# Will this change to a Trainium2 kernel pass its check?

The kernel runs 3 model parts in a row (sdxl, openelm, qwen317) on the 8 cores of one Trainium2 chip. It is written with Tile and Bass and kept as a source tree under src/, which a build step joins into one file. The check builds it, runs it in the instruction-level simulator with the race detector on, and compares the outputs with a reference. The source before the change passes.

## The change

~~~diff
--- a/src/common/fold.py
+++ b/src/common/fold.py
@@ -11,16 +11,15 @@
     for b in range(2):
         inst = s.pe.eng.matmul(pair[:, b, 0:320], s.k.t["lanes2"][:, :], row[:, 320 * b:320 * b + 320], start=alone, stop=alone)
     return s.pe.did(inst)
-def project(s, pair, lhs, w, steps, first=True, last=True):
+def project(s, pair, lhs, w, steps, first=True, last=True, banks=range(2)):
     pe, counts = s.pe, []
-    for b in range(2):
+    for b in banks:
         for i in steps:
             for c in range(2):
                 col = 640 * c + 320 * b
                 inst = pe.eng.matmul(pair[64 * c:64 * c + 64, b, 0:320], lhs(i), w(i)[:, col:col + 320],
                                      start=first and i == steps[0], stop=last and i == steps[-1])
-        if last:
-            counts.append(pe.did(inst))
+        counts.append(pe.did(inst))
     return counts
 PIECES = ((0, 3), (3, 5))
 def layer_norm(s, pair, n, gain, bias, xg, xn, st, small, stage, eps, ahead=None, beside=None):
--- a/src/schedule.py
+++ b/src/schedule.py
@@ -32,36 +32,37 @@
             send_next()
             with section(k, "sums") as s:
                 consts.make_sums(s)
-        stream.go("gate0", sent=["opS0", "opS1a", "opS1b", "ckvS"])
+        stream.go("gate0", "gate1", sent=["opS0", "opS1a", "opS1b", "ckvS"])
         cross_kv.halves(k)
         rows.first(k)
         cross.exchange_rows(k)
         cross.run(k)
-        stream.go("gate1", "up0", sent=["h2Sa", "h2Sb"])
+        stream.go("up0", "up1", sent=["h2Sa", "h2Sb"])
         cross.exchange_sums(k)
+        stream.go("down0", sent=["coS0", "coS1"])
         rows.last(k)
         ffn.gather(k)
         setup.burst(k, "small_tables", k.pool, tables.small_loads(k))
-        stream.go("up1", "down0", "down1", "e_qkv", "e_wo0", "e_wo1", "e_wo2", sent=["h3Sab"])
+        stream.go("down1", "e_qkv", "e_wo0", "e_wo1", "e_wo2", "e_gate", sent=["h3Sab"])
         ffn.run(k)
         ffn.exchange(k)
         hand_over.finish(k)
-        stream.go("e_gate", "e_up", *q("gate", 0, 2), sent=["rsS0", "rsS1", "rsS2", "rsS3a", "rsS3b"])
+        stream.go("e_up", *q("gate", 0, 4), sent=["rsS0", "rsS1", "rsS2", "rsS3a", "rsS3b"])
         with e_qkv.exchange(k):
             hand_over.run(k)
-        stream.go("e_down", *q("gate", 2, 4), sent=["e_kvS"])
+        stream.go("e_down", *q("gate", 4, 6), sent=["e_kvS"])
         hand_over.send_out(k)
         e_attn.run(k)
         e_ffn.gather(k)
-        stream.go(*q("gate", 4, 8), *q("up", 0, 5), sent=["e_hS"])
+        stream.go(*q("gate", 6, 8), *q("up", 0, 5), sent=["e_hS"])
         hand_over.store_out(k)
         with e_ffn.exchange(k):
             e_ffn.run(k)
-        stream.go(*q("up", 5, 8), *q("down", 0, 1), sent=["e_rsS0", "e_rsS1a", "e_rsS1b"])
+        stream.go(*q("up", 5, 8), sent=["e_rsS0", "e_rsS1a", "e_rsS1b"])
         q_intake.run(k)
         q_ffn.gather(k)
         q_intake.send_out(k)
-        stream.go(*q("down", 1, 4), sent=["q_hS"])
+        stream.go(*q("down", 0, 4), sent=["q_hS"])
         q_intake.store_out(k)
         q_ffn.run(k)
         q_ffn.exchange(k)
--- a/src/sdxl/cross.py
+++ b/src/sdxl/cross.py
@@ -15,100 +15,114 @@
         inst = pe.eng.transpose(view[:, i, :], t["ckH"][:, 128 * i:128 * i + 128], t["ident"][:, :])
     n = pe.did(inst)
     warm(s, 6, "rows")
-    return lambda: act.take(pe, n, t["ckT"][:], view)
+    return lambda: s.ready(act, act.take(pe, n, t["ckT"][:], view), s.k.pair[3])
 class Groups:
     def __init__(self, s):
         self.s, st = s, s.k.t["stc"]
         self.nmax, self.tot, self.inv = st[:, 0:10], st[:, 10:20], st[:, 20:30]
-        self.scored, self.exps = {}, {}
+        self.ps, self.at, self.found, self.exps, self.mixed = {}, {}, {}, {}, {}
     def blocks(self, g):
         side, first, n = GROUPS[g]
         return slice(BLOCKS * side + first, BLOCKS * side + first + n)
-    def rows(self, side, kk):
-        c, j = kk // 5, kk % 5
-        return self.s.k.t[("h2S", "h2R")[side] + "ab"[j // 3]][:, c, j % 3, :]
+    def cells(self, name, g):
+        return [self.s.k.t[name][:, b, :] for b in range(self.blocks(g).start, self.blocks(g).stop)]
     def queries(self, g, lane):
         s, t, (side, first, n) = self.s, self.s.k.t, GROUPS[g]
         ps = t.bank("cross", "queries", g).rearrange("p (b n) -> p b n", b=8)
+        rows = lambda kk: t[("h2S", "h2R")[side] + "ab"[kk % 5 // 3]][:, kk // 5, kk % 5 % 3, :]
         for b in range(n):
             for kk in TILES:
                 col = 128 * (first + b)
-                inst = s.pe.eng.matmul(ps[:, b, :], t["s_wcq"][:, kk, col:col + 128], self.rows(side, kk), start=kk == TILES[0], stop=kk == TILES[-1])
+                inst = s.pe.eng.matmul(ps[:, b, :], t["s_wcq"][:, kk, col:col + 128], rows(kk), start=kk == TILES[0], stop=kk == TILES[-1])
         return lane, lane.take(s.pe, s.pe.did(inst), t["cqT"][:, self.blocks(g), :], ps[:, 0:n, :], SCALE)
     def scores(self, g, ready):
         s, t, (_, first, n) = self.s, self.s.k.t, GROUPS[g]
         s.pe.wait(*ready)
-        ps, at = t.bank("cross", "scores", g).rearrange("p (b n) -> p b n", b=4), self.blocks(g).start
-        for b in range(n):
+        ps = self.ps[g] = t.bank("cross", "scores", g).rearrange("p (b n) -> p b n", b=4)[:, 0:n, :]
+        for b, query in enumerate(self.cells("cqT", g)):
             for p in range(2):
                 rows = slice(64 * p, 64 * p + 64)
-                inst = s.pe.eng.matmul(ps[rows, b, :], t["cqT"][rows, at + b, :], t["ckT"][rows, first + b, :], start=True, stop=True)
-        self.scored[g] = ps, s.pe.did(inst)
-    def softmax(self, g):
-        t, (_, _, n), cols = self.s.k.t, GROUPS[g], self.blocks(g)
-        ps, m = self.scored[g]
-        m = minus_max(self.s, m, ps[:, 0:n, :], self.nmax[:, cols])
-        self.exps[g] = exponentials(self.s, m, [ps[:, b, :] for b in range(n)], [t["cP"][:, b, :] for b in range(cols.start, cols.stop)],
-                                    self.nmax[:, cols], self.tot[:, cols])
+                inst = s.pe.eng.matmul(ps[rows, b, :], query[rows], t["ckT"][rows, first + b, :], start=True, stop=True)
+        self.at[g] = s.pe.did(inst)
+    def maxima(self, g):
+        self.found[g] = minus_max(self.s, self.at[g], self.ps[g], self.nmax[:, self.blocks(g)])
+    def exponentials(self, g):
+        cols, n = self.blocks(g), GROUPS[g][2]
+        self.exps[g] = exponentials(self.s, self.found[g], [self.ps[g][:, b, :] for b in range(n)], self.cells("cP", g), self.nmax[:, cols], self.tot[:, cols])
     def normalize(self, g):
-        t, cols = self.s.k.t, self.blocks(g)
-        return self.s.dve, divide(self.s, self.exps[g], [t["cP"][:, b, :] for b in range(cols.start, cols.stop)], self.tot[:, cols], self.inv[:, cols])
-    def turn(self, g, ready, lane):
-        s, t, n, cols = self.s, self.s.k.t, GROUPS[g][2], self.blocks(g)
+        cols = self.blocks(g)
+        return self.s.dve, divide(self.s, self.exps[g], self.cells("cP", g), self.tot[:, cols], self.inv[:, cols])
+    def turn(self, g, ready):
+        s, n = self.s, GROUPS[g][2]
         s.pe.wait(*ready)
-        pt = t.bank("cross", "turned", g).bitcast(BF16).rearrange("p (b n) -> p b n", b=8)
-        for b in range(n):
-            inst = s.pe.eng.transpose(pt[:, b, :], t["cP"][:, cols.start + b, :], t["ident"][:, :])
-        return lane, lane.take(s.pe, s.pe.did(inst), t["cPT"][:, cols, :], pt[:, 0:n, :])
+        self.ps[g] = s.k.t.bank("cross", "turned", g).bitcast(BF16).rearrange("p (b n) -> p b n", b=8)[:, 0:n, :]
+        for b, cell in enumerate(self.cells("cP", g)):
+            inst = s.pe.eng.transpose(self.ps[g][:, b, :], cell, s.k.t["ident"][:, :])
+        self.at[g] = s.pe.did(inst)
+    def put(self, g, lane):
+        return lane, lane.take(self.s.pe, self.at[g], self.s.k.t["cPT"][:, self.blocks(g), :], self.ps[g])
     def mix(self, g, ready, lane):
-        s, t, (_, first, n), cols = self.s, self.s.k.t, GROUPS[g], self.blocks(g)
+        s, t, (_, first, n), bank = self.s, self.s.k.t, GROUPS[g], g % 2
         s.pe.wait(*ready)
+        if bank in self.mixed:
+            s.pe.wait(*self.mixed[bank])
         mp = t.bank("cross", "mixed", g).rearrange("p (b n) -> p b n", b=8)
-        for b in range(n):
+        for b, cell in enumerate(self.cells("cPT", g)):
             for p in range(2):
                 col = 128 * (first + b) + 64 * p
-                inst = s.pe.eng.matmul(mp[64 * p:64 * p + 64, b, :], t["cvH"][:, col:col + 64], t["cPT"][:, cols.start + b, 64 * p:64 * p + 64], start=True, stop=True)
-        return lane, lane.take(s.pe, s.pe.did(inst), t["cmT"][:, cols, :], mp[:, 0:n, :])
+                inst = s.pe.eng.matmul(mp[64 * p:64 * p + 64, b, :], t["cvH"][:, col:col + 64], cell[:, 64 * p:64 * p + 64], start=True, stop=True)
+        self.mixed[bank] = lane, lane.take(s.pe, s.pe.did(inst), t["cmT"][:, self.blocks(g), :], mp[:, 0:n, :])
+        return self.mixed[bank]
 def attend(s):
     t, pe, act, dve, g = s.k.t, s.pe, s.act, s.dve, Groups(s)
-    own, theirs = t.pair_of("cross", "next"), t.pair_of("cross", "theirs")
     q = [g.queries(0, act), g.queries(1, dve)]
     s.ready(pe, pe.n, t["h2Sa"], t["h2Sb"])
     g.scores(0, q[0])
-    g.softmax(0)
-    g.scores(1, q[1])
-    g.softmax(1)
+    g.maxima(0)
+    g.exponentials(0)
     q += g.queries(2, dve), g.queries(3, dve)
     s.ready(pe, pe.n, t["s_wcq"])
+    for i in (2, 3, 1):
+        g.scores(i, q[i])
+    warm(s, 2, "cross")
     for i in (2, 3):
-        g.scores(i, q[i])
-        g.softmax(i)
-    pe.wait(act, g.exps[0])
-    warm(s, 2, "cross")
-    normed = {i: g.normalize(i) for i in (0, 2, 3)}
-    put = {2: g.turn(2, normed[2], act), 3: g.turn(3, normed[3], dve)}
-    normed[1] = g.normalize(1)
-    mixed = g.mix(2, put[2], act), g.mix(3, put[3], dve)
-    put |= {0: g.turn(0, normed[0], act), 1: g.turn(1, normed[1], dve)}
-    mix, w = (lambda i: t["cmT"][:, i, :]), (lambda i: t["s_wco"][:, i % BLOCKS, :])
-    for each in mixed:
+        g.maxima(i)
+        g.exponentials(i)
+    g.turn(0, g.normalize(0))
+    warm(s, 1, "cross")
+    g.maxima(1)
+    g.exponentials(1)
+    for i in (2, 3):
+        g.turn(i, g.normalize(i))
+    put = {2: g.put(2, dve), 3: g.put(3, act)}
+    theirs = g.mix(2, put[2], dve), g.mix(3, put[3], act)
+    put[0] = g.put(0, act)
+    normed = g.normalize(1)
+    pair, mix, w = t.pair_of("cross", "theirs"), (lambda i: t["cmT"][:, i, :]), (lambda i: t["s_wco"][:, i % BLOCKS, :])
+    for each in theirs:
         pe.wait(*each)
-    counts = project(s, theirs, mix, w, range(BLOCKS, 2 * BLOCKS))
-    for b, lane in enumerate((act, dve)):
-        out = t[f"coS{b}"]
-        s.ready(lane, lane.take(pe, counts[b], out[:], theirs[:, b, 0:320]), out)
-    for i in range(2):
-        pe.wait(*mixed[i])
-    for each in [g.mix(0, put[0], act), g.mix(1, put[1], dve)]:
+    def send(b, lane):
+        n = project(s, pair, mix, w, range(BLOCKS, 2 * BLOCKS), banks=(b,))[0]
+        s.ready(lane, lane.take(pe, n, t[f"coS{b}"][:], pair[:, b, 0:320]), t[f"coS{b}"])
+    send(0, act)
+    g.turn(1, normed)
+    put[1] = g.put(1, dve)
+    own = [g.mix(0, put[0], act)]
+    send(1, dve)
+    own.append(g.mix(1, put[1], act))
+    for each in own:
         pe.wait(*each)
-    project(s, own, mix, w, range(BLOCKS), first=False, last=False)
+    project(s, t.pair_of("cross", "next"), mix, w, range(BLOCKS), first=False, last=False)
 def run(k):
+    t, others = k.t, (k.pair[0], k.pair[1], k.pair[3])
     with section(k, "cross") as s:
+        s.early(s.act, t["cqT"][:, 0, 0:1], t["cP"][:, 0, 0:1], t["stc"][:, 10:11])
+        s.early(s.dve, t["cqT"][:, 3, 0:1], t["stc"][:, 0:1])
         attend(s)
         s.finished(s.pe, "h2Ra", "h2Rb", "ckT", "cqT", "cP", "cPT", "cmT", "cvH", "s_wco", "ident", *k.pair)
         s.seal(s.act, s.dve)
-        s.finished(s.act, "stc", "cP", "cPT", "cmT", "cqT", "epsc", *k.pair)
-        s.finished(s.dve, "stc", "cP", "cPT", "cmT", "cqT", *k.pair)
+        s.finished(s.act, "stc", "cP", "cPT", "cmT", "cqT", "epsc", *others)
+        s.finished(s.dve, "stc", "cP", "cPT", "cmT", "cqT", *others)
 def exchange_rows(k):
     to_sibling(k, [(k.t["h2R" + x], k.t["h2S" + x]) for x in "ab"])
 def exchange_sums(k):
--- a/src/sdxl/ffn.py
+++ b/src/sdxl/ffn.py
@@ -24,7 +24,7 @@
                        first=steps[0] == order[0], last=steps[-1] == order[-1])
         if n:
             out[i] = q, ps, n
-    ahead = 0
+    ahead = 8 - HIDDEN
     for steps in ROWS_SENT[:-1]:
         for i in range(HIDDEN):
             product(gates, t["s_wg"], i, steps)
--- a/src/sdxl/plan.py
+++ b/src/sdxl/plan.py
@@ -6,8 +6,8 @@
              ("out0", (5, 7, 6), ("product", "spare")), ("out1", (0, 1, 3, 2), ("scores", "turned")), ("idle", (4,), ("mixed",))],
     "rows": [("sums", (0, 1), ()), ("spread", (2, 3, 4, 5), ()), ("vectors", (7,), ()), ("small", (2,), ("spread",)),
              ("turned", (3, 2), ("spread", "small")), ("keys_turned", (7,), ("vectors",)), ("next", (4, 5), ("spread",)), ("spare", (6,), ())],
-    "cross": [("next", (4, 5), ()), ("queries", (6, 7, 6, 7), ()), ("scores", (0, 1, 2, 3), ()), ("spare", (0,), ("scores",)),
-              ("turned", (0, 1, 2, 3), ("scores", "spare")), ("mixed", (6, 7, 6, 7), ("queries",)), ("theirs", (2, 3), ("turned",))],
+    "cross": [("next", (4, 5), ()), ("queries", (6, 7, 6, 7), ()), ("scores", (0, 1, 2, 3), ()), ("spare", (7,), ("queries",)),
+              ("turned", (0, 1, 2, 3), ("scores",)), ("mixed", (6, 7, 6, 7), ("queries", "spare")), ("theirs", (2, 3), ("turned",))],
     "ffn": [("spare", (7,), ()), ("ring", tuple(range(8)), ("spare",))],
     "sum": [("sums", (6, 7), ()), ("spare", (4,), ())],
 }
@@ -24,12 +24,12 @@
     ("s_wg", 0, [128, 10, 640], BF16, "s_mix", "s_ffn"),
     ("s_wu", 12800, [128, 10, 640], BF16, "s_mix", "s_ffn"),
     ("s_wdn", 111360, [128, 5, 1280], BF16, "s_mix", "s_ffn"),
-    ("stl", 132352, [128, 20], F32, "s_rows", "s_rows"),
+    ("stl", 105088, [128, 20], F32, "s_rows", "s_rows"),
     ("resid", 133376, [128, 640], F32, "s_oproj", "end"),
     ("rows6", 166912, [2, 6, 640], BF16, "setup", "s_rows"),
     ("row_down", 135936, [2, 640], BF16, "setup", "e_in"),
     ("norm4", 161792, [128, 4, 640], BF16, "s_rows", "s_rows"),
-    ("xg", 199680, [128, 640], F32, "s_rows", "s_rows"),
+    ("xg", 105472, [128, 640], F32, "s_rows", "s_rows"),
     *((f"opR{m}", 37120 + 2560 * m, [128, 1280], BF16, "s_self", "s_oproj") for m in range(2)),
     ("ckR", 141312, [128, 8, 160], BF16, "s_self", "s_rows"),
     ("cvR", 143872, [128, 8, 160], BF16, "s_self", "s_rows"),
@@ -55,18 +55,18 @@
     ("mem", 111360, [128, 2048], BF16, "setup", "s_self"),
     ("memT", 115456, [128, 16, 128], BF16, "s_self", "s_self"),
     ("ckvS", 146432, [128, 320], BF16, "s_self", "s_mix"),
-    ("ckT", 179712, [128, 5, 128], BF16, "s_rows", "s_rows"),
-    ("c_xn", 182272, [128, 640], BF16, "s_rows", "s_rows"),
+    ("ckT", 92160 + 1280, [128, 5, 128], BF16, "s_rows", "s_rows"),
+    ("c_xn", 94720, [128, 640], BF16, "s_rows", "s_rows"),
     *((f"{n}H", 90880 + 1280 * i, [128, 640], BF16, "s_oproj", "s_rows") for i, n in enumerate(("ck", "cv"))),
     *((f"h2{x}a", 85760 + 1280 * i, [128, 2, 3, 64], BF16, "s_rows", "s_rows") for i, x in enumerate("SR")),
     *((f"h2{x}b", 86528 + 1280 * i, [128, 2, 2, 64], BF16, "s_rows", "s_rows") for i, x in enumerate("SR")),
     *((f"co{x}{b}", 88320 + 640 * (2 * i + b), [128, 320], BF16, "s_rows", "s_rows") for i, x in enumerate("SR") for b in range(2)),
-    ("cqT", 186112, [128, 10, 64], BF16, "s_rows", "s_rows"),
-    ("cmT", 187392, [128, 10, 64], BF16, "s_rows", "s_rows"),
-    ("cP", 194560, [128, 10, 128], BF16, "s_rows", "s_rows"),
-    ("cPT", 197120, [128, 10, 128], BF16, "s_rows", "s_rows"),
-    ("stc", 132864, [128, 32], F32, "s_rows", "s_rows"),
-    ("f_xn", 177152, [128, 640], BF16, "s_rows", "s_rows"),
+    ("cqT", 96000, [128, 10, 64], BF16, "s_rows", "s_rows"),
+    ("cmT", 97280, [128, 10, 64], BF16, "s_rows", "s_rows"),
+    ("cP", 98560, [128, 10, 128], BF16, "s_rows", "s_rows"),
+    ("cPT", 101120, [128, 10, 128], BF16, "s_rows", "s_rows"),
+    ("stc", 103680, [128, 32], F32, "s_rows", "s_rows"),
+    ("f_xn", 103808, [128, 640], BF16, "s_rows", "s_rows"),
     ("h3Sab", 139776, [128, 2, 3, 64], BF16, "s_rows", "s_ag"),
     ("h3Sc", 140544, [128, 2, 2, 64], BF16, "s_rows", "s_ag"),
     ("hid", 187392, [128, 5, 512], BF16, "s_ffn", "s_ffn"),
--- a/src/sdxl/rows.py
+++ b/src/sdxl/rows.py
@@ -47,16 +47,17 @@
         def ahead():
             add_partial(s, again, last=False)
             warm(s, 3, "rows")
+        s.ready(s.dve, copied, k.pair[3])
         norm(s, sums, n, 0, t["c_xn"], (t["h2Sa"], t["h2Sb"]), ahead=ahead, beside=lambda: cross.turn_keys(s, copied))
         s.finished(s.pe, "opR0", "opR1", "sumF", "xr", "turnX", "rows6", "lanes2", "ident", "pair2", "ckH", "c_xn", "stl", "vstage1", *k.pair)
         s.seal(s.act, s.dve)
-        s.finished(s.act, "stl", "epsc", "norm4", "ckT", *k.pair)
-        s.finished(s.dve, "norm4", "xg", "vecs1", "stl", "c_xn", *k.pair)
+        s.finished(s.act, "stl", "epsc", "norm4", "ckT", *k.pair[1:3])
+        s.finished(s.dve, "norm4", "xg", "vecs1", "stl", "c_xn", *k.pair[0:3])
 def last(k):
     t = k.t
     with section(k, "rows_end") as s:
         sums, counts = t.pair_of("rows", "next"), []
-        warm(s, 6, "rows")
+        warm(s, 2, "rows")
         for b in range(2):
             counts.append(s.pe.did(s.pe.eng.matmul(sums[:, b, 0:320], t["ident"][:, :], t[f"coR{b}"][:], start=False, stop=True)))
         norm(s, sums, counts, 1, t["f_xn"], (t["h3Sab"], t["h3Sc"]))
~~~

## Review

The diff moves many tiles of lifetime s_rows in src/sdxl/plan.py, for example ckT from 179712 to 93440 and xg from 199680 to 105472, and it rewrites the bank table of "cross". Which tiles lie at those bytes, and in which lifetimes, according to the layout in that file?

~~~text
$ cat -n src/sdxl/plan.py | sed -n '1,80p'
1	from src.common.arena import F32, BF16
2	BANKS = {
3	    "ln1": [("turned", (0, 1, 2), ()), ("vectors", (7,), ()), ("spare", (6,), ())],
4	    "qkv": [("spare", (6,), ()), ("k", (4, 5), ()), ("v", (7, 0), ()), ("q", (1, 2), ()), ("last", (3,), ()), ("mem", (4, 5), ("k",))],
5	    "attn": [("scores", (0, 1), ()), ("turned", (2, 3), ()), ("mixed", (4, 4, 4), ()), ("spare", (7,), ()), ("product", (6,), ()),
6	             ("out0", (5, 7, 6), ("product", "spare")), ("out1", (0, 1, 3, 2), ("scores", "turned")), ("idle", (4,), ("mixed",))],
7	    "rows": [("sums", (0, 1), ()), ("spread", (2, 3, 4, 5), ()), ("vectors", (7,), ()), ("small", (2,), ("spread",)),
8	             ("turned", (3, 2), ("spread", "small")), ("keys_turned", (7,), ("vectors",)), ("next", (4, 5), ("spread",)), ("spare", (6,), ())],
9	    "cross": [("next", (4, 5), ()), ("queries", (6, 7, 6, 7), ()), ("scores", (0, 1, 2, 3), ()), ("spare", (0,), ("scores",)),
10	              ("turned", (0, 1, 2, 3), ("scores", "spare")), ("mixed", (6, 7, 6, 7), ("queries",)), ("theirs", (2, 3), ("turned",))],
11	    "ffn": [("spare", (7,), ()), ("ring", tuple(range(8)), ("spare",))],
12	    "sum": [("sums", (6, 7), ()), ("spare", (4,), ())],
13	}
14	REGIONS = [
15	    ("s_wq", 0, [128, 10, 320], BF16, "setup", "s_self"),
16	    ("s_wk", 6400, [128, 10, 320], BF16, "setup", "s_self"),
17	    ("s_wv", 12800, [128, 10, 320], BF16, "setup", "s_self"),
18	    ("s_wckv", 19200, [128, 2, 16, 160], BF16, "setup", "s_self"),
19	    ("s_wo", 29440, [128, 3, 1280], BF16, "setup", "s_self"),
20	    ("opS0", 47360, [128, 1280], BF16, "s_self", "s_mix"),
21	    *((f"opS1{c}", 49920 + 1280 * i, [128, 640], BF16, "s_self", "s_mix") for i, c in enumerate("ab")),
22	    ("s_wcq", 60160, [128, 10, 640], BF16, "setup", "s_rows"),
23	    ("s_wco", 72960, [128, 5, 1280], BF16, "setup", "s_rows"),
24	    ("s_wg", 0, [128, 10, 640], BF16, "s_mix", "s_ffn"),
25	    ("s_wu", 12800, [128, 10, 640], BF16, "s_mix", "s_ffn"),
26	    ("s_wdn", 111360, [128, 5, 1280], BF16, "s_mix", "s_ffn"),
27	    ("stl", 132352, [128, 20], F32, "s_rows", "s_rows"),
28	    ("resid", 133376, [128, 640], F32, "s_oproj", "end"),
29	    ("rows6", 166912, [2, 6, 640], BF16, "setup", "s_rows"),
30	    ("row_down", 135936, [2, 640], BF16, "setup", "e_in"),
31	    ("norm4", 161792, [128, 4, 640], BF16, "s_rows", "s_rows"),
32	    ("xg", 199680, [128, 640], F32, "s_rows", "s_rows"),
33	    *((f"opR{m}", 37120 + 2560 * m, [128, 1280], BF16, "s_self", "s_oproj") for m in range(2)),
34	    ("ckR", 141312, [128, 8, 160], BF16, "s_self", "s_rows"),
35	    ("cvR", 143872, [128, 8, 160], BF16, "s_self", "s_rows"),
36	    ("h3Ra", 146432, [128, 8, 192], BF16, "s_ag", "s_ffn"),
37	    ("h3Rb", 149504, [128, 8, 192], BF16, "s_ag", "s_ffn"),
38	    ("h3Rc", 152576, [128, 8, 256], BF16, "s_ag", "s_ffn"),
39	    ("rsRa", 156672, [128, 3840], BF16, "s_rs", "e_in"),
40	    ("rsRb", 164352, [128, 1280], BF16, "s_rs", "e_in"),
41	    ("y0R", 166912, [128, 8, 640], BF16, "s_ffn", "end"),
42	    *((f"x{j}", 156672 + 2560 * j, [128, 1280], BF16, "setup", "s_self") for j in range(2)),
43	    *((f"xn{j}", 161792 + 2560 * j, [128, 1280], BF16, "s_self", "s_self") for j in range(2)),
44	    ("st1", 132608, [128, 64], F32, "s_self", "s_self"),
45	    ("st2", 132864, [128, 30], F32, "s_self", "s_self"),
46	    ("hT", 177152, [128, 10, 256], BF16, "s_self", "s_self"),
47	    *((name, a, [128, 2, 256], BF16, "s_self", "s_self") for name, a in (("qT", 187392), ("kTo", 188928), ("kTr", 190464))),
48	    *((name, a, [64, 256], BF16, "s_self", "s_self") for name, a in (("qT2", 188416), ("kTo2", 189952), ("kTr2", 191488))),
49	    ("vo", 192000, [128, 2, 320], BF16, "s_self", "s_self"),
50	    ("vr", 193280, [128, 2, 320], BF16, "s_self", "s_self"),
51	    ("P", 194560, [128, 4, 512], BF16, "s_self", "s_self"),
52	    ("PT", 198656, [128, 3, 4, 256], BF16, "s_self", "s_self"),
53	    ("mixS", 52480, [128, 3, 256], BF16, "setup", "s_self"),
54	    ("xr", 204800, [128, 640], BF16, "setup", "s_oproj"),
55	    ("mem", 111360, [128, 2048], BF16, "setup", "s_self"),
56	    ("memT", 115456, [128, 16, 128], BF16, "s_self", "s_self"),
57	    ("ckvS", 146432, [128, 320], BF16, "s_self", "s_mix"),
58	    ("ckT", 179712, [128, 5, 128], BF16, "s_rows", "s_rows"),
59	    ("c_xn", 182272, [128, 640], BF16, "s_rows", "s_rows"),
60	    *((f"{n}H", 90880 + 1280 * i, [128, 640], BF16, "s_oproj", "s_rows") for i, n in enumerate(("ck", "cv"))),
61	    *((f"h2{x}a", 85760 + 1280 * i, [128, 2, 3, 64], BF16, "s_rows", "s_rows") for i, x in enumerate("SR")),
62	    *((f"h2{x}b", 86528 + 1280 * i, [128, 2, 2, 64], BF16, "s_rows", "s_rows") for i, x in enumerate("SR")),
63	    *((f"co{x}{b}", 88320 + 640 * (2 * i + b), [128, 320], BF16, "s_rows", "s_rows") for i, x in enumerate("SR") for b in range(2)),
64	    ("cqT", 186112, [128, 10, 64], BF16, "s_rows", "s_rows"),
65	    ("cmT", 187392, [128, 10, 64], BF16, "s_rows", "s_rows"),
66	    ("cP", 194560, [128, 10, 128], BF16, "s_rows", "s_rows"),
67	    ("cPT", 197120, [128, 10, 128], BF16, "s_rows", "s_rows"),
68	    ("stc", 132864, [128, 32], F32, "s_rows", "s_rows"),
69	    ("f_xn", 177152, [128, 640], BF16, "s_rows", "s_rows"),
70	    ("h3Sab", 139776, [128, 2, 3, 64], BF16, "s_rows", "s_ag"),
71	    ("h3Sc", 140544, [128, 2, 2, 64], BF16, "s_rows", "s_ag"),
72	    ("hid", 187392, [128, 5, 512], BF16, "s_ffn", "s_ffn"),
73	    ("gel", 192512, [128, 2, 512], BF16, "s_ffn", "s_ffn"),
74	    *((f"rsS{m}", 194560 + 2560 * m, [128, 1280], BF16, "s_ffn", "s_rs") for m in range(3)),
75	    *((f"rsS3{c}", 202240 + 1280 * i, [128, 640], BF16, "s_ffn", "s_rs") for i, c in enumerate("ab")),
76	    ("y0", 204800, [128, 640], BF16, "e_in", "end"),
77	]
~~~

The diff puts the moved tiles between 93440 and 108032, with a gap from the end of stl at 105168 to xg at 105472; none of the other entries of that file lie there. The diff names e_qkv, e_gate and other streamed weights too: which other files place tiles by byte offset at these addresses, and with which lifetimes?

~~~text
$ grep -rnE '\("?[a-z_0-9A-Z{}"]+", [0-9]{2,6}.*\[|", a|REGIONS|e_gate|e_wo|"s_rows"|"s_mix"' src
src/sdxl/cross_kv.py:21:            inst = s.pe.eng.matmul(self.ps.rearrange("p (a n) -> p a n", a=2), t["memT"][:, kk, :], t["s_wckv"][:, :, kk, :], start=kk == 0, stop=kk == KT_MEM - 1)
src/sdxl/plan.py:14:REGIONS = [
src/sdxl/plan.py:16:    ("s_wk", 6400, [128, 10, 320], BF16, "setup", "s_self"),
src/sdxl/plan.py:17:    ("s_wv", 12800, [128, 10, 320], BF16, "setup", "s_self"),
src/sdxl/plan.py:18:    ("s_wckv", 19200, [128, 2, 16, 160], BF16, "setup", "s_self"),
src/sdxl/plan.py:19:    ("s_wo", 29440, [128, 3, 1280], BF16, "setup", "s_self"),
src/sdxl/plan.py:20:    ("opS0", 47360, [128, 1280], BF16, "s_self", "s_mix"),
src/sdxl/plan.py:21:    *((f"opS1{c}", 49920 + 1280 * i, [128, 640], BF16, "s_self", "s_mix") for i, c in enumerate("ab")),
src/sdxl/plan.py:22:    ("s_wcq", 60160, [128, 10, 640], BF16, "setup", "s_rows"),
src/sdxl/plan.py:23:    ("s_wco", 72960, [128, 5, 1280], BF16, "setup", "s_rows"),
src/sdxl/plan.py:24:    ("s_wg", 0, [128, 10, 640], BF16, "s_mix", "s_ffn"),
src/sdxl/plan.py:25:    ("s_wu", 12800, [128, 10, 640], BF16, "s_mix", "s_ffn"),
src/sdxl/plan.py:26:    ("s_wdn", 111360, [128, 5, 1280], BF16, "s_mix", "s_ffn"),
src/sdxl/plan.py:27:    ("stl", 132352, [128, 20], F32, "s_rows", "s_rows"),
src/sdxl/plan.py:28:    ("resid", 133376, [128, 640], F32, "s_oproj", "end"),
src/sdxl/plan.py:29:    ("rows6", 166912, [2, 6, 640], BF16, "setup", "s_rows"),
src/sdxl/plan.py:30:    ("row_down", 135936, [2, 640], BF16, "setup", "e_in"),
src/sdxl/plan.py:31:    ("norm4", 161792, [128, 4, 640], BF16, "s_rows", "s_rows"),
src/sdxl/plan.py:32:    ("xg", 199680, [128, 640], F32, "s_rows", "s_rows"),
src/sdxl/plan.py:33:    *((f"opR{m}", 37120 + 2560 * m, [128, 1280], BF16, "s_self", "s_oproj") for m in range(2)),
src/sdxl/plan.py:34:    ("ckR", 141312, [128, 8, 160], BF16, "s_self", "s_rows"),
src/sdxl/plan.py:35:    ("cvR", 143872, [128, 8, 160], BF16, "s_self", "s_rows"),
src/sdxl/plan.py:36:    ("h3Ra", 146432, [128, 8, 192], BF16, "s_ag", "s_ffn"),
src/sdxl/plan.py:37:    ("h3Rb", 149504, [128, 8, 192], BF16, "s_ag", "s_ffn"),
src/sdxl/plan.py:38:    ("h3Rc", 152576, [128, 8, 256], BF16, "s_ag", "s_ffn"),
src/sdxl/plan.py:39:    ("rsRa", 156672, [128, 3840], BF16, "s_rs", "e_in"),
src/sdxl/plan.py:40:    ("rsRb", 164352, [128, 1280], BF16, "s_rs", "e_in"),
src/sdxl/plan.py:41:    ("y0R", 166912, [128, 8, 640], BF16, "s_ffn", "end"),
src/sdxl/plan.py:42:    *((f"x{j}", 156672 + 2560 * j, [128, 1280], BF16, "setup", "s_self") for j in range(2)),
src/sdxl/plan.py:43:    *((f"xn{j}", 161792 + 2560 * j, [128, 1280], BF16, "s_self", "s_self") for j in range(2)),
src/sdxl/plan.py:44:    ("st1", 132608, [128, 64], F32, "s_self", "s_self"),
src/sdxl/plan.py:45:    ("st2", 132864, [128, 30], F32, "s_self", "s_self"),
src/sdxl/plan.py:46:    ("hT", 177152, [128, 10, 256], BF16, "s_self", "s_self"),
src/sdxl/plan.py:49:    ("vo", 192000, [128, 2, 320], BF16, "s_self", "s_self"),
src/sdxl/plan.py:50:    ("vr", 193280, [128, 2, 320], BF16, "s_self", "s_self"),
src/sdxl/plan.py:51:    ("P", 194560, [128, 4, 512], BF16, "s_self", "s_self"),
src/sdxl/plan.py:52:    ("PT", 198656, [128, 3, 4, 256], BF16, "s_self", "s_self"),
src/sdxl/plan.py:53:    ("mixS", 52480, [128, 3, 256], BF16, "setup", "s_self"),
src/sdxl/plan.py:54:    ("xr", 204800, [128, 640], BF16, "setup", "s_oproj"),
src/sdxl/plan.py:55:    ("mem", 111360, [128, 2048], BF16, "setup", "s_self"),
(144 lines in all)
~~~

The 40 lines printed stop inside src/sdxl/plan.py, so other placing files stay unseen. Open hazards: shared bytes, first writes to the new tiles, banks, and weight order. The diff adds s.early and more s.ready calls: where are early, ready, finished, seal, take, pair_of, section and stream.go defined?

~~~text
$ grep -rnE 'def (early|ready|finished|seal|take|did|wait|pair_of|bank|section|go|warm|minus_max|exponentials|divide|send_next|to_sibling|norm|fits|q|halves|make_sums)\(|^REGIONS|^class |import .*REGIONS' src
src/sdxl/cross_kv.py:14:class Products:
src/sdxl/cross_kv.py:18:    def go(self, n):
src/sdxl/cross_kv.py:25:    def take(self):
src/sdxl/cross_kv.py:32:def halves(k):
src/sdxl/cross.py:19:class Groups:
src/sdxl/attn.py:11:class Heads:
src/sdxl/rows.py:7:def norm(s, sums, n, i, xn, pieces, **shadow):
src/sdxl/plan.py:14:REGIONS = [
src/qwen317/plan.py:7:REGIONS = [
src/schedule.py:15:def q(what, a, b):
src/common/warm.py:1:def warm(s, n, stage, use="spare", cut=1):
src/common/arena.py:5:class Arena:
src/common/arena.py:21:    def bank(self, stage, use, i=0):
src/common/arena.py:23:    def pair_of(self, stage, use, i=0):
src/common/banks.py:1:class Banks:
src/common/banks.py:5:    def take(self):
src/common/stream.py:11:class Stream:
src/common/stream.py:26:    def go(self, *steps, sent=()):
src/common/order.py:3:class Lane:
src/common/order.py:9:    def did(self, inst):
src/common/order.py:13:    def wait(self, lane, n=None):
src/common/order.py:24:    def take(self, pe, n, out, src, scale=None):
src/common/order.py:27:class Section:
src/common/order.py:33:    def ready(self, lane, n, *tensors):
src/common/order.py:35:    def finished(self, lane, *tensors):
src/common/order.py:37:    def early(self, lane, *parts):
src/common/order.py:48:    def seal(self, *lanes):
src/common/order.py:58:def section(k, name):
src/common/consts.py:13:REGIONS = [
src/common/consts.py:63:def make_sums(s):
src/common/fold.py:4:def halves(ap):
src/common/exchange.py:20:        def send_next():
src/common/exchange.py:38:def to_sibling(k, pairs, own=None):
src/common/softmax.py:2:def minus_max(s, n, ps, out):
src/common/softmax.py:5:def exponentials(s, n, ps, P, nmax, tot):
src/common/softmax.py:10:def divide(s, n, P, tot, inv):
src/common/kernel.py:7:class Kernel:
src/openelm/plan.py:10:REGIONS = [
src/build.py:43:class Module:
~~~

The last grep pointed to src/common/order.py, lines 3 to 58, for Lane, ready, finished, early, seal and section, and to src/common/arena.py for banks. What does a lane wait for, and what do ready, finished and early do with the parts handed to them?

~~~text
$ cat -n src/common/order.py | sed -n '1,75p'
1	from contextlib import contextmanager
2	from concourse import mybir
3	class Lane:
4	    def __init__(self, name, eng, sem):
5	        self.name, self.eng, self.sem = name, eng, sem
6	        self.start()
7	    def start(self):
8	        self.n, self.seen = 0, {}
9	    def did(self, inst):
10	        inst.then_inc(self.sem, 1)
11	        self.n += 1
12	        return self.n
13	    def wait(self, lane, n=None):
14	        n = lane.n if n is None else n
15	        if self.seen.get(lane.name, 0) < n:
16	            self.eng.wait_ge(lane.sem, n)
17	            self.seen[lane.name] = n
18	    def copy(self, out, src, scale=None):
19	        if self.name == "act":
20	            return self.did(self.eng.copy(out, src) if scale is None else self.eng.activation(out, src, mybir.ActivationFunctionType.Copy, scale=scale))
21	        if scale is None:
22	            return self.did(self.eng.tensor_copy(out, src))
23	        return self.did(self.eng.tensor_scalar(out=out, in0=src, scalar1=scale, scalar2=None, op0=mybir.AluOpType.mult))
24	    def take(self, pe, n, out, src, scale=None):
25	        self.wait(pe, n)
26	        return self.copy(out, src, scale)
27	class Section:
28	    def __init__(self, k, done):
29	        self.k, self.done, self.last, self.sealed = k, done, [], []
30	        self.pe, self.act, self.dve, self.pool = (k.lanes[n] for n in ("pe", "act", "dve", "pool"))
31	        for lane in k.lanes.values():
32	            lane.start()
33	    def ready(self, lane, n, *tensors):
34	        self.done.setdefault((lane.sem, n), []).extend(t[:] for t in tensors)
35	    def finished(self, lane, *tensors):
36	        self.last.append((lane, [self.k.t[t] if isinstance(t, str) else t for t in tensors]))
37	    def early(self, lane, *parts):
38	        for part in parts:
39	            if lane.name == "act":
40	                lane.did(lane.eng.copy(part, self.k.t["epsc"][0:part.shape[0], 0:1]))
41	            else:
42	                lane.did(lane.eng.memset(part, 0.0))
43	        lane.wait(lane)
44	    def touch(self, bank, *tensors):
45	        for t in tensors:
46	            col = self.k.t[t][:, 0, 0:1]
47	            self.pe.eng.matmul(bank[0:1, 0:1], col, col, start=True, stop=True)
48	    def seal(self, *lanes):
49	        self.sealed += lanes
50	    def close(self):
51	        for lane in self.sealed:
52	            mark = self.k.t["seal_" + lane.name]
53	            lane.did(lane.eng.copy(mark[:], self.k.t["epsc"][0:1, 0:1]) if lane.name == "act" else lane.eng.memset(mark[:], 0.0))
54	            self.finished(lane, mark)
55	        for lane, tensors in self.last:
56	            self.ready(lane, lane.n, *tensors)
57	@contextmanager
58	def section(k, name):
59	    done = {}
60	    with k.tc.tile_critical(name=name, done=done):
61	        s = Section(k, done)
62	        yield s
63	        s.close()
~~~

Lane.take waits for one PE count, ready files tensors under a (semaphore, count) pair, and early does one small write per part, then waits for its own lane. The grep pointed to src/common/arena.py, lines 21 and 23, for bank and pair_of: which banks form k.pair[3], and how is a bank's handover between stage uses checked?

~~~text
$ cat -n src/common/arena.py | sed -n '1,60p'
1	from concourse import mybir
2	F32, BF16 = mybir.dt.float32, mybir.dt.bfloat16
3	SLAB = 212480
4	SIZE = {F32: 4, BF16: 2}
5	class Arena:
6	    def __init__(self, nc, steps):
7	        self.nc, self.steps, self.regions, self.at, self.uses = nc, steps, [], {}, {}
8	        slab = nc.alloc_sbuf_tensor("arena", [128, SLAB // 4], F32)
9	        self.base = nc.lookup_mloc(slab).addr
10	        self.pair = [nc.alloc_psum_tensor(f"pair{i}", [128, 2, 512], F32) for i in range(4)]
11	    def plan_banks(self, table):
12	        for stage, uses in table.items():
13	            holder = {}
14	            for use, banks, leaving in uses:
15	                for q in banks:
16	                    assert holder.get(q, use) in (use, *leaving), f"{stage}: {use} takes bank {q} of {holder[q]}"
17	                    holder[q] = use
18	            self.uses[stage] = {use: banks for use, banks, _ in uses}
19	    def banks(self, stage, use):
20	        return [self.pair[q // 2][:, q % 2, :] for q in self.uses[stage][use]]
21	    def bank(self, stage, use, i=0):
22	        return self.banks(stage, use)[i]
23	    def pair_of(self, stage, use, i=0):
24	        a, b = self.uses[stage][use][2 * i:2 * i + 2]
25	        assert a % 2 == 0 and b == a + 1
26	        return self.pair[a // 2]
27	    def place(self, name, offset, shape, dtype, first, last):
28	        size = SIZE[dtype]
29	        for n in shape[1:]:
30	            size *= n
31	        a, b = self.steps.index(first), self.steps.index(last)
32	        assert a <= b and name not in self.at, f"{name}: {first} comes after {last}, or a name used twice"
33	        assert offset % 32 == 0 and offset + size <= SLAB, f"{name}: [{offset}, {offset + size}) does not fit"
34	        for other, lo, hi, c, d in self.regions:
35	            clash = offset < hi and lo < offset + size and a <= d and c <= b
36	            assert not clash, f"{name} and {other} share bytes while both are live"
37	        self.regions.append((name, offset, offset + size, a, b))
38	        self.at[name] = self.nc.alloc_sbuf_tensor_at(name, list(shape), dtype, offset=self.base + offset)
39	    def place_all(self, table):
40	        for row in table:
41	            self.place(*row)
42	    def __getitem__(self, name):
43	        return self.at[name]
~~~

k.pair[3] is banks 6 and 7, place asserts against shared bytes by lifetime, and plan_banks only checks names of uses, not waits. In the diff scores(1), which waited for q[1], now follows queries(3), which also takes bank 7. Do GROUPS and the unchanged lines of src/sdxl/cross.py hold another PE wait?

~~~text
$ cat -n src/sdxl/cross.py | sed -n '1,76p'
1	from src.common.arena import BF16
2	from src.common.exchange import to_sibling
3	from src.common.fold import project
4	from src.common.order import section
5	from src.common.softmax import divide, exponentials, minus_max
6	from src.common.warm import warm
7	from src.sdxl.config import BLOCKS, ROWS_SENT, SCALE
8	GROUPS = ((0, 0, 3), (0, 3, 2), (1, 0, 3), (1, 3, 2))
9	TILES = [kk for piece in (ROWS_SENT[0] + ROWS_SENT[1], ROWS_SENT[2]) for kk in piece]
10	def turn_keys(s, free):
11	    t, pe, act = s.k.t, s.pe, s.act
12	    pe.wait(s.dve, free)
13	    view = t.bank("rows", "keys_turned").bitcast(BF16).rearrange("p (k n) -> p k n", k=8)[:, 0:BLOCKS, :]
14	    for i in range(BLOCKS):
15	        inst = pe.eng.transpose(view[:, i, :], t["ckH"][:, 128 * i:128 * i + 128], t["ident"][:, :])
16	    n = pe.did(inst)
17	    warm(s, 6, "rows")
18	    return lambda: act.take(pe, n, t["ckT"][:], view)
19	class Groups:
20	    def __init__(self, s):
21	        self.s, st = s, s.k.t["stc"]
22	        self.nmax, self.tot, self.inv = st[:, 0:10], st[:, 10:20], st[:, 20:30]
23	        self.scored, self.exps = {}, {}
24	    def blocks(self, g):
25	        side, first, n = GROUPS[g]
26	        return slice(BLOCKS * side + first, BLOCKS * side + first + n)
27	    def rows(self, side, kk):
28	        c, j = kk // 5, kk % 5
29	        return self.s.k.t[("h2S", "h2R")[side] + "ab"[j // 3]][:, c, j % 3, :]
30	    def queries(self, g, lane):
31	        s, t, (side, first, n) = self.s, self.s.k.t, GROUPS[g]
32	        ps = t.bank("cross", "queries", g).rearrange("p (b n) -> p b n", b=8)
33	        for b in range(n):
34	            for kk in TILES:
35	                col = 128 * (first + b)
36	                inst = s.pe.eng.matmul(ps[:, b, :], t["s_wcq"][:, kk, col:col + 128], self.rows(side, kk), start=kk == TILES[0], stop=kk == TILES[-1])
37	        return lane, lane.take(s.pe, s.pe.did(inst), t["cqT"][:, self.blocks(g), :], ps[:, 0:n, :], SCALE)
38	    def scores(self, g, ready):
39	        s, t, (_, first, n) = self.s, self.s.k.t, GROUPS[g]
40	        s.pe.wait(*ready)
41	        ps, at = t.bank("cross", "scores", g).rearrange("p (b n) -> p b n", b=4), self.blocks(g).start
42	        for b in range(n):
43	            for p in range(2):
44	                rows = slice(64 * p, 64 * p + 64)
45	                inst = s.pe.eng.matmul(ps[rows, b, :], t["cqT"][rows, at + b, :], t["ckT"][rows, first + b, :], start=True, stop=True)
46	        self.scored[g] = ps, s.pe.did(inst)
47	    def softmax(self, g):
48	        t, (_, _, n), cols = self.s.k.t, GROUPS[g], self.blocks(g)
49	        ps, m = self.scored[g]
50	        m = minus_max(self.s, m, ps[:, 0:n, :], self.nmax[:, cols])
51	        self.exps[g] = exponentials(self.s, m, [ps[:, b, :] for b in range(n)], [t["cP"][:, b, :] for b in range(cols.start, cols.stop)],
52	                                    self.nmax[:, cols], self.tot[:, cols])
53	    def normalize(self, g):
54	        t, cols = self.s.k.t, self.blocks(g)
55	        return self.s.dve, divide(self.s, self.exps[g], [t["cP"][:, b, :] for b in range(cols.start, cols.stop)], self.tot[:, cols], self.inv[:, cols])
56	    def turn(self, g, ready, lane):
57	        s, t, n, cols = self.s, self.s.k.t, GROUPS[g][2], self.blocks(g)
58	        s.pe.wait(*ready)
59	        pt = t.bank("cross", "turned", g).bitcast(BF16).rearrange("p (b n) -> p b n", b=8)
60	        for b in range(n):
61	            inst = s.pe.eng.transpose(pt[:, b, :], t["cP"][:, cols.start + b, :], t["ident"][:, :])
62	        return lane, lane.take(s.pe, s.pe.did(inst), t["cPT"][:, cols, :], pt[:, 0:n, :])
63	    def mix(self, g, ready, lane):
64	        s, t, (_, first, n), cols = self.s, self.s.k.t, GROUPS[g], self.blocks(g)
65	        s.pe.wait(*ready)
66	        mp = t.bank("cross", "mixed", g).rearrange("p (b n) -> p b n", b=8)
67	        for b in range(n):
68	            for p in range(2):
69	                col = 128 * (first + b) + 64 * p
70	                inst = s.pe.eng.matmul(mp[64 * p:64 * p + 64, b, :], t["cvH"][:, col:col + 64], t["cPT"][:, cols.start + b, 64 * p:64 * p + 64], start=True, stop=True)
71	        return lane, lane.take(s.pe, s.pe.did(inst), t["cmT"][:, cols, :], mp[:, 0:n, :])
72	def attend(s):
73	    t, pe, act, dve, g = s.k.t, s.pe, s.act, s.dve, Groups(s)
74	    own, theirs = t.pair_of("cross", "next"), t.pair_of("cross", "theirs")
75	    q = [g.queries(0, act), g.queries(1, dve)]
76	    s.ready(pe, pe.n, t["h2Sa"], t["h2Sb"])
~~~

With the bank table of src/sdxl/plan.py, those lines put groups 1 and 3 both on bank 7, and the one PE wait printed for a query copy is in scores, line 40. Softmax helpers could still matter. How does the simulator judge a PE write against an unawaited DVE read of PSUM: by order or by time, and does PSUM count?

~~~text
$ grep -rnE '[Rr]ace.?[Dd]etect|happens.before|vector.?clock|race condition|detect_race' docs
(library or docs, not printed)
~~~

Groups 1 and 3 share bank 7 by the printed lines, so the missing wait for q[1] stays open until the helpers between are read. The diff calls minus_max and exponentials, defined in src/common/softmax.py by an earlier grep: does either of them make PE wait for DVE?

~~~text
$ cat -n src/common/softmax.py | sed -n '1,30p'
1	from src.common.kernel import Act, Alu, AX
2	def minus_max(s, n, ps, out):
3	    s.dve.wait(s.pe, n)
4	    return s.dve.did(s.dve.eng.tensor_reduce(out=out, in_=ps, axis=AX.X, op=Alu.max, negate=True))
5	def exponentials(s, n, ps, P, nmax, tot):
6	    s.act.wait(s.dve, n)
7	    for b, (src, out) in enumerate(zip(ps, P)):
8	        n = s.act.did(s.act.eng.activation(out, src, Act.Exp, bias=nmax[:, b:b + 1], accum_out=tot[:, b:b + 1]))
9	    return n
10	def divide(s, n, P, tot, inv):
11	    dve = s.dve
12	    dve.wait(s.act, n)
13	    dve.wait(dve, dve.did(dve.eng.reciprocal(inv, tot)))
14	    for b, out in enumerate(P):
15	        n = dve.did(dve.eng.tensor_scalar(out=out, in0=out, scalar1=inv[:, b:b + 1], scalar2=None, op0=Alu.mult))
16	    return n
~~~

The softmax lines show DVE and Act waiting, never PE, so queries(3) reaches bank 7 without a wait on q[1]; the PSUM page, docs/trainium-docs/memories/02-psum.md near line 206, says unordered accesses of two engines in one bank and quadrant are reported. Could shared bytes stop the build first? Which tiles does src/openelm/plan.py place?

~~~text
$ cat -n src/openelm/plan.py | sed -n '1,55p'
1	from src.common.arena import F32, BF16
2	BANKS = {
3	    "e_intake": [("picked", (0,), ()), ("small", (1,), ()), ("turned", (2,), ()), ("spare", (7,), ())],
4	    "e_qkv": [("products", (4, 5), ()), ("kv_turned", (3,), ()), ("q_turned", (6,), ())],
5	    "e_attn": [("scores", (0, 1, 2), ()), ("turned", (3, 4, 5), ()), ("values", (6,), ()), ("spare", (7,), ()), ("mixed", (6,), ("values",)),
6	               ("sums", (0,), ("scores",)), ("small", (1,), ("scores",)), ("rows_turned", (2,), ("scores",))],
7	    "e_ffn": [("spare", (7,), ()), ("ring", tuple(range(8)), ("spare",))],
8	    "e_sum": [("sums", (0,), ()), ("spare", (4,), ())],
9	}
10	REGIONS = [
11	    ("e_wq", 25600, [128, 12, 768], BF16, "s_ag", "e_in"),
12	    ("e_wkv", 44032, [128, 2, 12, 192], BF16, "s_ag", "e_in"),
13	    ("e_wo", 53248, [128, 6, 1536], BF16, "s_ag", "e_attn"),
14	    ("e_wg", 71680, [128, 12, 448], BF16, "s_ag", "e_ffn"),
15	    ("e_wu", 82432, [128, 12, 448], BF16, "s_rs", "e_ffn"),
16	    ("e_wdn", 93184, [128, 4, 1536], BF16, "s_ag", "e_ffn"),
17	    ("e_tab", 207360, [96, 4, 5, 32], F32, "s_ffn", "e_in"),
18	    ("e_mask", 209920, [128, 256], BF16, "s_ffn", "e_attn"),
19	    ("e_cs", 210688, [96, 2, 32], BF16, "s_ag", "s_ffn"),
20	    ("e_g", 210816, [96, 2, 64], BF16, "s_ag", "s_ffn"),
21	    ("e_iq", 211072, [128, 1], F32, "s_ag", "s_ffn"),
22	    ("e_ik", 206080, [128, 256], BF16, "s_ffn", "s_ffn"),
23	    ("kvR", 139776, [128, 8, 3, 32], BF16, "e_kv", "e_attn"),
24	    *((f"e_hR{c}", 150528 + 2048 * i, [128, 8, 128], BF16, "e_ag", "e_ffn") for i, c in enumerate("abc")),
25	    ("e_rsRa", 156672, [128, 1536], BF16, "e_rs", "q_in"),
26	    ("e_rsRb", 159744, [128, 1536], BF16, "e_rs", "q_in"),
27	    ("y1R", 61440, [128, 8, 384], BF16, "e_ffn", "end"),
28	    ("ste", 132352, [128, 32], F32, "e_in", "q_in"),
29	    ("e_xn", 177152, [128, 384], BF16, "e_in", "e_attn"),
30	    ("e_hT", 178176, [128, 12, 32], BF16, "e_in", "e_in"),
31	    ("e_q5", 179200, [96, 5, 64], F32, "e_in", "e_in"),
32	    ("e_tmp", 180480, [96, 4, 5, 32], F32, "e_in", "e_in"),
33	    ("e_rot", 183040, [96, 6, 64], BF16, "e_in", "e_in"),
34	    ("e_kvS", 183808, [128, 96], BF16, "e_in", "e_kv"),
35	    ("e_qT", 184064, [64, 3, 128], BF16, "e_in", "e_attn"),
36	    ("e_v", 184832, [128, 3, 2, 64], BF16, "e_attn", "e_attn"),
37	    ("e_P", 185600, [128, 3, 256], BF16, "e_attn", "e_attn"),
38	    ("e_sq", 187392, [96, 5, 64], F32, "e_in", "e_in"),
39	    ("e_PT", 187392, [128, 3, 2, 128], BF16, "e_attn", "e_attn"),
40	    ("e_mT", 188928, [128, 6, 32], BF16, "e_attn", "e_attn"),
41	    ("e_hS", 189440, [128, 12, 32], BF16, "e_attn", "e_ag"),
42	    ("e_hid", 190208, [128, 4, 256], BF16, "e_ffn", "e_ffn"),
43	    ("e_sil", 192512, [128, 2, 256], BF16, "e_ffn", "e_ffn"),
44	    ("e_rsS0", 194560, [128, 1536], BF16, "e_ffn", "e_rs"),
45	    *((f"e_rsS1{c}", 197632 + 1536 * i, [128, 768], BF16, "e_ffn", "e_rs") for i, c in enumerate("ab")),
46	    ("y1", 200704, [128, 384], BF16, "q_in", "end"),
47	]
~~~

The order of streamed weights changes too, and a weight sent before its bytes are free could block the build. The earlier grep pointed to Stream.go at line 26 of src/common/stream.py: on which queue do the steps go, and what does the sent argument hold back?

~~~text
$ cat -n src/common/stream.py | sed -n '1,60p'
1	RING = 6
2	def tiles(w, p=128):
3	    return w.rearrange("(k p) n -> p k n", p=p)
4	def runs(w, groups, tiles):
5	    return w.rearrange("(g p j) n -> p g j n", g=groups, j=tiles)
6	def in_columns(tensor, part, source, n=2):
7	    width = source.shape[-1] // n
8	    return [(tensor, part[..., width * i:width * i + width], source[..., width * i:width * i + width]) for i in range(n)]
9	def by_row(tensor, part, source):
10	    return [(tensor, part[:, :, j], source[:, :, j]) for j in range(source.shape[2])]
11	class Stream:
12	    def __init__(self, k, loads):
13	        self.k, self.loads, self.i = k, loads, 0
14	        self.sems = [k.tc.alloc_semaphore(f"stream{i}") for i in range(RING)]
15	    def issue(self, done, steps):
16	        sp, counts = self.k.sp, [0] * RING
17	        for step in steps:
18	            for tensor, part, source in self.loads[step]:
19	                r = self.i % RING
20	                if counts[r]:
21	                    sp.wait_ge(self.sems[r], counts[r])
22	                sp.dma_start(out=part, in_=source).then_inc(self.sems[r], 16)
23	                counts[r] += 16
24	                done.setdefault((self.sems[r], counts[r]), []).append(tensor[:])
25	                self.i += 1
26	    def go(self, *steps, sent=()):
27	        k, done = self.k, {}
28	        with k.tc.tile_critical(name="stream_" + steps[0], done=done):
29	            for name in sent:
30	                k.sp.clobber_nop([k.sp.lower_ap(k.t[name][:])])
31	            self.issue(done, steps)
32	            next(iter(done.values())).extend(k.t[name][:] for name in sent)
~~~

Stream.issue issues the loads in order on SP, after go's no-ops on the sent tiles. In src/openelm/plan.py e_wdn, 93184 to 105472, starts at s_ag, after the moved tiles' s_rows if steps run so. Which tiles last to q steps or to the end, and in what order are the steps named?

~~~text
$ grep -rnE ', "[a-z_]+", "(end|q_[a-z]+)"\)|"s_oproj", "s_|s_oproj.*s_mix.*s_rows' src
src/sdxl/plan.py:28:    ("resid", 133376, [128, 640], F32, "s_oproj", "end"),
src/sdxl/plan.py:41:    ("y0R", 166912, [128, 8, 640], BF16, "s_ffn", "end"),
src/sdxl/plan.py:60:    *((f"{n}H", 90880 + 1280 * i, [128, 640], BF16, "s_oproj", "s_rows") for i, n in enumerate(("ck", "cv"))),
src/sdxl/plan.py:76:    ("y0", 204800, [128, 640], BF16, "e_in", "end"),
src/qwen317/plan.py:8:    ("q_wg", 0, [128, 16, 768], BF16, "s_rs", "q_ffn"),
src/qwen317/plan.py:9:    ("q_wu", 24576, [128, 16, 768], BF16, "e_ag", "q_ffn"),
src/qwen317/plan.py:10:    *((f"q_wdn{a}", 105472 + 12288 * a, [128, 3, 2048], BF16, "e_ag", "q_ffn") for a in range(2)),
src/qwen317/plan.py:11:    ("pickQ", 211136, [128, 64], F32, "s_ffn", "q_sum"),
src/qwen317/plan.py:12:    ("q_hR", 147456, [128, 8, 192], BF16, "q_ag", "q_ffn"),
src/qwen317/plan.py:13:    ("q_rsR", 156672, [128, 2048], BF16, "q_rs", "q_sum"),
src/qwen317/plan.py:14:    ("y2R", 53248, [128, 4, 512], BF16, "q_sum", "end"),
src/qwen317/plan.py:15:    ("q_xn", 177152, [128, 512], BF16, "q_in", "q_in"),
src/qwen317/plan.py:16:    ("q_hS", 178176, [128, 12, 16], BF16, "q_in", "q_ag"),
src/qwen317/plan.py:17:    ("q_hT", 179200, [128, 16, 128], BF16, "q_ffn", "q_ffn"),
src/qwen317/plan.py:18:    ("q_sil", 183296, [128, 2, 384], BF16, "q_ffn", "q_ffn"),
src/qwen317/plan.py:19:    ("q_hn", 184832, [128, 768], BF16, "q_ffn", "q_ffn"),
src/qwen317/plan.py:20:    ("q_hid", 187392, [128, 6, 128], BF16, "q_ffn", "q_ffn"),
src/qwen317/plan.py:21:    *((f"q_rsS{n}", 194560 + 1024 * n, [128, 512], BF16, "q_ffn", "q_rs") for n in range(4)),
src/qwen317/plan.py:22:    *((f"y2_{b}", 201728 + 512 * b, [64, 256], BF16, "q_sum", "end") for b in range(2)),
src/qwen317/ffn.py:72:        s.touch(t.bank("q_ffn", "spare"), "q_wg", "q_wu")
src/schedule.py:7:STEPS = ["setup", "s_self", "s_ckv", "s_mix", "s_oproj", "s_cq", "s_rows", "s_ag", "s_ffn", "s_rs", "e_in", "e_kv", "e_attn", "e_ag", "e_ffn", "e_rs",
src/common/consts.py:14:    ("ident", 130048, [128, 128], BF16, "setup", "end"),
src/common/consts.py:15:    ("pair2", 130560, [128, 128], F32, "setup", "end"),
src/common/consts.py:16:    ("pair4", 131072, [128, 128], F32, "setup", "end"),
src/common/consts.py:18:    ("vecs1", 131680, [128, 50], F32, "s_rows", "end"),
src/common/consts.py:21:    ("epsc", 211904, [128, 2], F32, "setup", "end"),
src/common/consts.py:22:    ("seal_act", 133248, [1, 1], F32, "setup", "end"),
src/common/consts.py:23:    ("seal_dve", 133280, [1, 1], F32, "setup", "end"),
src/common/consts.py:26:    ("sumE", 210432, [128, 2, 2, 16], BF16, "setup", "end"),
src/common/consts.py:30:    ("identf", 211968, [128, 128], F32, "setup", "end"),
src/openelm/plan.py:25:    ("e_rsRa", 156672, [128, 1536], BF16, "e_rs", "q_in"),
src/openelm/plan.py:26:    ("e_rsRb", 159744, [128, 1536], BF16, "e_rs", "q_in"),
src/openelm/plan.py:27:    ("y1R", 61440, [128, 8, 384], BF16, "e_ffn", "end"),
src/openelm/plan.py:28:    ("ste", 132352, [128, 32], F32, "e_in", "q_in"),
src/openelm/plan.py:46:    ("y1", 200704, [128, 384], BF16, "q_in", "end"),
~~~

In the printed openelm plan e_wdn overlaps the moved tiles only with a later first step, while constants could still lie near xg, 105472 to 108032. The diff hunk of src/schedule.py changes eight go lines and adds one: what stands ahead of and between them, and could SP wait there for something that comes later?

~~~text
$ cat -n src/schedule.py | sed -n '12,72p'
12	    for table in (s_plan.BANKS, e_plan.BANKS, q_plan.BANKS):
13	        k.t.plan_banks(table)
14	    return Stream(k, s_loads.loads(k) | e_loads.loads(k) | q_loads.loads(k))
15	def q(what, a, b):
16	    return [f"q_{what}{i}" for i in range(a, b)]
17	def run(k):
18	    stream = plan(k)
19	    with k.tc.manual_schedule():
20	        setup.load_first(k)
21	        stream.go("x", "qkv")
22	        with section(k, "constants") as s:
23	            consts.make(s)
24	        stream.go("ckv", "wo")
25	        setup.load_rows(k)
26	        stream.go("wcq", "wco")
27	        qkv.run(k)
28	        qkv.exchange(k)
29	        with attn.exchange(k) as send_next:
30	            setup.load(k)
31	            attn.run(k)
32	            send_next()
33	            with section(k, "sums") as s:
34	                consts.make_sums(s)
35	        stream.go("gate0", sent=["opS0", "opS1a", "opS1b", "ckvS"])
36	        cross_kv.halves(k)
37	        rows.first(k)
38	        cross.exchange_rows(k)
39	        cross.run(k)
40	        stream.go("gate1", "up0", sent=["h2Sa", "h2Sb"])
41	        cross.exchange_sums(k)
42	        rows.last(k)
43	        ffn.gather(k)
44	        setup.burst(k, "small_tables", k.pool, tables.small_loads(k))
45	        stream.go("up1", "down0", "down1", "e_qkv", "e_wo0", "e_wo1", "e_wo2", sent=["h3Sab"])
46	        ffn.run(k)
47	        ffn.exchange(k)
48	        hand_over.finish(k)
49	        stream.go("e_gate", "e_up", *q("gate", 0, 2), sent=["rsS0", "rsS1", "rsS2", "rsS3a", "rsS3b"])
50	        with e_qkv.exchange(k):
51	            hand_over.run(k)
52	        stream.go("e_down", *q("gate", 2, 4), sent=["e_kvS"])
53	        hand_over.send_out(k)
54	        e_attn.run(k)
55	        e_ffn.gather(k)
56	        stream.go(*q("gate", 4, 8), *q("up", 0, 5), sent=["e_hS"])
57	        hand_over.store_out(k)
58	        with e_ffn.exchange(k):
59	            e_ffn.run(k)
60	        stream.go(*q("up", 5, 8), *q("down", 0, 1), sent=["e_rsS0", "e_rsS1a", "e_rsS1b"])
61	        q_intake.run(k)
62	        q_ffn.gather(k)
63	        q_intake.send_out(k)
64	        stream.go(*q("down", 1, 4), sent=["q_hS"])
65	        q_intake.store_out(k)
66	        q_ffn.run(k)
67	        q_ffn.exchange(k)
68	        q_ffn.finish(k)
~~~

The moved weights keep later places than the work whose bytes they reuse, and STEPS puts s_rows before s_ag, so e_wdn follows the moved tiles. No SP cycle shows in these lines. The bank 7 handover is the hazard that fires on the lines read; does the check report it as a race?

## Verdict

1. The change reorders attend in src/sdxl/cross.py, moves its tiles and reorders streamed weights. 2. Banks: "queries" is (6, 7, 6, 7), so queries(1) and queries(3) both use bank 7; DVE copies group 1 out of it. 3. Before, scores(1, q[1]) preceded queries(2) and queries(3), and line 40, pe.wait(*ready), held PE until the DVE copy had finished. 4. Now scores(1) comes after queries(3). In attend's own code, ahead of queries(3), PE waits only for q[0], on Act. maxima(0) and exponentials(0) make DVE and Act wait, not PE (softmax.py lines 2 to 9); take makes DVE wait for PE (order.py line 25). In attend's own code, Act's copy for q[0] does not wait for DVE. PE may therefore write bank 7 while DVE still reads it. plan_banks checks use names only. 5. Bank 6 is ordered by q[0]. Turned cells wait for normalize, theirs for both puts through mix, and the later mixes for self.mixed. 6. Bytes: place asserts on overlap of live tiles; e_wdn overlaps the moved tiles but starts at s_ag, after s_rows. 7. Streams: q_wg spans 0 to 24576, used before by s_wg and s_wu until s_ffn, and its loads follow ffn.run. A build cycle looks unlikely, but Tile's own entry waits and the early pair[3] release were not fully read, so they stay open. 8. The unordered PE write and DVE read of bank 7 weigh most: a data race.

Forecast: data race.

## The check

~~~text
tile_stack_sdxl_openelm_qwen317.py: 41 modules, 1839 lines
E   concourse.bass_interp.WorkerRaceCondition: Worker process crashed during simulation: 1 (exit code 1), 2 (exit code 1), 3 (exit code 1), 4 (exit code 1), 5 (exit code 1), 6 (exit code 1)
E   Worker 1 raised bass_rust.PsumBankConflict: PSUM bank conflict (core 0): PE WRITE(pair3) and the earlier DVE READ(pair3) both use PSUM bank 7, partitions 0-31, and nothing orders them: the earlier instruction is DVE instruction #90 and engine PE is only synchronized with DVE instructions through #87. Two engines may not access one 2048-byte PSUM bank within the same 32-partition quadrant at the same time, reads included and whether or not their bytes overlap (here partitions 0-127 on DVE and 0-127 on PE): the bank is one single-ported RAM per partition and the hardware does not arbitrate. On trn2 the NEFF runs to completion and NRT reports TRAINIUM_NC_ERROR_TYPE_PSUM_COLLISION (NRT_EXEC_COMPLETED_WITH_ERR, code 1004), a colliding read can return corrupted data and a colliding Activation or DVE write is mostly dropped; measured for every pairing of a PE write, an Activation read or write and a DVE read or write in one block, clean across quadrants and across banks. Order the two with a semaphore wait, or put them on different banks. (neuron-cc's scheduler fences such pairs, in a p
E   Prior Instruction I-4488 : DVE TensorScalarPtr wait:S[DMAHOSTGEN1_88]>=48 out=[dt.bfloat16@timed_kernel/cqT_174_set+192:[[640, 128], [1, 128]]] in=[dt.float32@pair3_set+512:[[1024, 128], [1, 128]], 0.125] op0=AluOpType.mult reverse0=False op1=AluOpType.bypass reverse1=False apply_transpose=False is_tensor_scalar_addr=False is_scalar_tensor_tensor=False is_tensor_tensor_scan=False negate_second_output=False  update:S[lane_dve]++1 layer=timed_kernel
E   Current Instruction I-4534 :  PE Matmult out=[dt.float32@pair3_set+512:[[1024, 128], [1, 64]]] in=[dt.bfloat16@timed_kernel/h2Ra_167_set:[[384, 128], [1, 64]], dt.bfloat16@timed_kernel/s_wcq_119_set+384:[[6400, 128], [1, 128]]] start_tensor_calc=True stop_tensor_calc=False tile_size=(128, 128) tile_position=(0, 0)  layer=timed_kernel
E   Prior READ AP: PhysicalAccessPattern(ap=[[1024, 128], [1, 128]], offset=512, dtype=dt.float32, dynamic_ap_info=None, memref='pair3', memsetref='pair3_set', shape_register=None, bass_ap=None)
E   Current WRITE AP: PhysicalAccessPattern(ap=[[1024, 128], [1, 64]], offset=512, dtype=dt.float32, dynamic_ap_info=None, memref='pair3', memsetref='pair3_set', shape_register=None, bass_ap=None)
E   Prior Instruction Traceback:
E     File "test_sim_stack_sdxl_openelm_qwen317.py", line 1161, in test_tile_stack_sdxl_openelm_qwen317
E       _rtest()
E     File "test_sim_stack_sdxl_openelm_qwen317.py", line 867, in test_tile_stack_sdxl_openelm_qwen317
E       _ret = tile_stack_sdxl_openelm_qwen317_kernel(tc, ins, outs)
E     File "src/main.py:14, in tile_stack_sdxl_openelm_qwen317_kernel
E       schedule__run(common_kernel__Kernel(tc, ins, outs, schedule__STEPS))
E     File "src/schedule.py:39, in schedule__run
E       sdxl_cross__run(k)
E     File "src/sdxl/cross.py:121, in sdxl_cross__run
E       sdxl_cross__attend(s)
E     File "src/sdxl/cross.py:78, in sdxl_cross__attend
E       q = [g.queries(0, act), g.queries(1, dve)]
E     File "src/sdxl/cross.py:37, in queries
E       return lane, lane.take(s.pe, s.pe.did(inst), t["cqT"][:, self.blocks(g), :], ps[:, 0:n, :], sdxl_config__SCALE)
E     File "src/common/order.py:26, in take
E       return self.copy(out, src, scale)
E     File "src/common/order.py:23, in copy
E       return self.did(self.eng.tensor_scalar(out=out, in0=src, scalar1=scale, scalar2=None, op0=common_order__mybir.AluOpType.mult))
E   Current Instruction Traceback:
E     File "test_sim_stack_sdxl_openelm_qwen317.py", line 1161, in test_tile_stack_sdxl_openelm_qwen317
E       _rtest()
E     File "test_sim_stack_sdxl_openelm_qwen317.py", line 867, in test_tile_stack_sdxl_openelm_qwen317
E       _ret = tile_stack_sdxl_openelm_qwen317_kernel(tc, ins, outs)
E     File "src/main.py:14, in tile_stack_sdxl_openelm_qwen317_kernel
E       schedule__run(common_kernel__Kernel(tc, ins, outs, schedule__STEPS))
E     File "src/schedule.py:39, in schedule__run
E       sdxl_cross__run(k)
E     File "src/sdxl/cross.py:121, in sdxl_cross__run
E       sdxl_cross__attend(s)
E     File "src/sdxl/cross.py:83, in sdxl_cross__attend
E       q += g.queries(2, dve), g.queries(3, dve)
E     File "src/sdxl/cross.py:36, in queries
E       inst = s.pe.eng.matmul(ps[:, b, :], t["s_wcq"][:, kk, col:col + 128], rows(kk), start=kk == sdxl_cross__TILES[0], stop=kk == sdxl_cross__TILES[-1])
E   (The other workers' errors are in this exception's `raised`, and on stderr.)
1 failed
~~~

## Finding the cause

The check answered yes: a PsumBankConflict on bank 7 between the DVE copy of queries(1) and the PE write of queries(3). Another hunk drops k.pair[0] and pair[3] from Act's finished list in src/sdxl/rows.py; fold.py holds layer_norm there by the diff. Which engines read the sums in pair 0?

~~~text
$ cat -n src/common/fold.py | sed -n '14,75p'
14	def project(s, pair, lhs, w, steps, first=True, last=True, banks=range(2)):
15	    pe, counts = s.pe, []
16	    for b in banks:
17	        for i in steps:
18	            for c in range(2):
19	                col = 640 * c + 320 * b
20	                inst = pe.eng.matmul(pair[64 * c:64 * c + 64, b, 0:320], lhs(i), w(i)[:, col:col + 320],
21	                                     start=first and i == steps[0], stop=last and i == steps[-1])
22	        counts.append(pe.did(inst))
23	    return counts
24	PIECES = ((0, 3), (3, 5))
25	def layer_norm(s, pair, n, gain, bias, xg, xn, st, small, stage, eps, ahead=None, beside=None):
26	    k, pe, act, dve = s.k, s.pe, s.act, s.dve
27	    bn, mom, tot = st[:, 0:12].rearrange("p (a b) -> p a b", b=6), st[:, 12:14], st[:, 14:18]
28	    ahead() if ahead else warm(s, 5, stage)
29	    for b in range(2):
30	        dve.wait(pe, n[b])
31	        m = dve.did(dve.eng.bn_stats(out=bn[:, b, :], in_=pair[:, b, 0:320]))
32	    dve.wait(dve, m)
33	    dve.wait(dve, dve.did(dve.eng.bn_aggr(out=mom, in_=bn)))
34	    m = dve.did(dve.eng.scalar_tensor_tensor(out=mom[:, 1:2], in0=mom[:, 0:1], scalar=mom[:, 0:1], in1=mom[:, 1:2], op0=Alu.mult, op1=Alu.add))
35	    pe.wait(dve, m)
36	    m = pe.did(pe.eng.matmul(small[:, 0:2], k.t["pair2"][:, :], mom, start=True, stop=True))
37	    put = beside() if beside else warm(s, 6, stage)
38	    dve.wait(pe, m)
39	    dve.wait(dve, dve.did(dve.eng.tensor_copy(tot[:, 0:2], small[:, 0:2])))
40	    m = dve.did(dve.eng.scalar_tensor_tensor(out=tot[:, 2:3], in0=tot[:, 0:1], scalar=tot[:, 0:1], in1=tot[:, 1:2], op0=Alu.mult, op1=Alu.subtract))
41	    act.wait(dve, m)
42	    r = tot[:, 3:4]
43	    act.wait(act, act.did(act.eng.activation(r, tot[:, 2:3], Act.Ln, scale=-1.0, bias=k.eps[eps])))
44	    a = act.did(act.eng.activation(r, r, Act.Exp, scale=-0.5))
45	    if put:
46	        put()
47	    dve.wait(dve, dve.did(dve.eng.scalar_tensor_tensor(out=halves(xg[:]), in0=pair[:, :, 0:320], scalar=tot[:, 0:1], in1=halves(gain), op0=Alu.subtract, op1=Alu.mult)))
48	    dve.wait(act, a)
49	    pieces = [slice(128 * a, 128 * b) for a, b in PIECES]
50	    return [dve.did(dve.eng.scalar_tensor_tensor(out=xn[:, c], in0=xg[:, c], scalar=r, in1=bias[:, c], op0=Alu.mult, op1=Alu.add)) for c in pieces]
51	def turn(s, xn, ready, outs, banks):
52	    pe, done = s.pe, []
53	    for (a, b), bank, n, lane, out in zip(PIECES, banks, ready, (s.act, s.dve), outs):
54	        ps = bank.bitcast(BF16)[:, 0:128 * (b - a)].rearrange("p (j n) -> p j n", j=b - a)
55	        pe.wait(*n)
56	        for j in range(a, b):
57	            inst = pe.eng.transpose(ps[:, j - a, :], xn[:, 128 * j:128 * j + 128], s.k.t["ident"][:, :])
58	        done.append(lane.take(pe, pe.did(inst), out, ps.rearrange("p j (c n) -> p j c n", c=2)))
59	    return done
~~~

The diff also hands pair[3] over at the DVE count called copied, in src/sdxl/rows.py, and at the Act count of the ckT copy, in turn_keys of src/sdxl/cross.py. Which accesses to pairs 0 and 3 do first and norm make, and on which engines, around those counts?

~~~text
$ cat -n src/sdxl/rows.py | sed -n '1,68p'
1	from src.common.consts import turn_vectors
2	from src.common.fold import add_row, halves, layer_norm, start_from, turn
3	from src.common.order import section
4	from src.common.warm import warm
5	from src.sdxl import cross
6	from src.sdxl.config import EPS
7	def norm(s, sums, n, i, xn, pieces, **shadow):
8	    t = s.k.t
9	    n = layer_norm(s, sums, n, t["norm4"][:, 2 * i, :], t["norm4"][:, 2 * i + 1, :], t["xg"], xn, t["stl"], t.bank("rows", "small"), "rows", EPS, **shadow)
10	    n = turn(s, xn, [(s.dve, m) for m in n], [x[:].rearrange("p c j n -> p j c n") for x in pieces], t.banks("rows", "turned"))
11	    for lane, m, x in zip((s.act, s.dve), n, pieces):
12	        s.ready(lane, m, x)
13	def spread(s):
14	    t, put = s.k.t, []
15	    for i in range(4):
16	        pair, lane = t.pair_of("rows", "spread", i % 2), (s.dve, s.act)[i % 2]
17	        if i == 2:
18	            warm(s, 4, "rows", cut=2)
19	        if i > 1:
20	            s.pe.wait(*put[i - 2])
21	        n = add_row(s, pair, t["rows6"][:, 2 + i, :], alone=True)
22	        put.append((lane, lane.take(s.pe, n, halves(t["norm4"][:, i, :]), pair[:, :, 0:320])))
23	    copied = turn_vectors(s, 1, t.bank("rows", "vectors"))()
24	    warm(s, 2, "rows", cut=2)
25	    s.pe.wait(*put[2])
26	    s.pe.wait(*put[3])
27	    return copied
28	def add_partial(s, pair, last=True):
29	    t, counts = s.k.t, []
30	    for m in range(2):
31	        for b in range(2):
32	            for c in range(2):
33	                col = 640 * c + 320 * b
34	                inst = s.pe.eng.matmul(pair[64 * c:64 * c + 64, b, 0:320], t["sumF"][:, m].rearrange("p h e t -> p (h e t)"), t[f"opR{m}"][:, col:col + 320], start=False, stop=last and m == 1)
35	            if m:
36	                counts.append(s.pe.did(inst))
37	    return counts
38	def first(k):
39	    t = k.t
40	    with section(k, "rows") as s:
41	        sums, again = t.pair_of("rows", "sums"), t.pair_of("rows", "next")
42	        start_from(s, sums, t["xr"], t["turnX"], t["rows6"][:, 0, :])
43	        copied = spread(s)
44	        start_from(s, again, t["xr"], t["turnX"], t["rows6"][:, 0, :])
45	        add_row(s, again, t["rows6"][:, 1, :])
46	        n = add_partial(s, sums)
47	        def ahead():
48	            add_partial(s, again, last=False)
49	            warm(s, 3, "rows")
50	        s.ready(s.dve, copied, k.pair[3])
51	        norm(s, sums, n, 0, t["c_xn"], (t["h2Sa"], t["h2Sb"]), ahead=ahead, beside=lambda: cross.turn_keys(s, copied))
52	        s.finished(s.pe, "opR0", "opR1", "sumF", "xr", "turnX", "rows6", "lanes2", "ident", "pair2", "ckH", "c_xn", "stl", "vstage1", *k.pair)
53	        s.seal(s.act, s.dve)
54	        s.finished(s.act, "stl", "epsc", "norm4", "ckT", *k.pair[1:3])
55	        s.finished(s.dve, "norm4", "xg", "vecs1", "stl", "c_xn", *k.pair[0:3])
56	def last(k):
57	    t = k.t
58	    with section(k, "rows_end") as s:
59	        sums, counts = t.pair_of("rows", "next"), []
60	        warm(s, 2, "rows")
61	        for b in range(2):
62	            counts.append(s.pe.did(s.pe.eng.matmul(sums[:, b, 0:320], t["ident"][:, :], t[f"coR{b}"][:], start=False, stop=True)))
63	        norm(s, sums, counts, 1, t["f_xn"], (t["h3Sab"], t["h3Sc"]))
64	        s.dve.did(s.dve.eng.tensor_copy(halves(t["resid"][:]), sums[:, :, 0:320]))
65	        warm(s, 6, "rows")
66	        s.finished(s.pe, "coR0", "coR1", "ident", "pair2", "f_xn", "stl", *k.pair[1:])
67	        s.seal(s.act)
68	        s.finished(s.act, "stl", "epsc", k.pair[1])
~~~

In layer_norm DVE alone reads the sums in pair 0, and only the ckT copy is Act's in pair 3, so the rows.py release shows no gap here. Those lines leave the q[1] wait as the cause. Does a PE wait between queries(2) and queries(3) cure the conflict and keep the new order?

The message names PSUM bank 7: a PE Matmult from src/sdxl/cross.py line 83, queries(3), writes pair3 while DVE instruction #90, the scaled copy of queries(1) from line 78, may still read it; PE is synchronized with DVE only through #87. The table in src/sdxl/plan.py gives "queries" the banks (6, 7, 6, 7). Before the change, scores(1, q[1]) stood ahead of queries(2) and queries(3), so the pe.wait in scores held PE until that copy was done. The change moved scores(1) behind queries(3), into the loop over (2, 3, 1). Ahead of queries(3) PE now waits for q[0] on Act, and neither maxima(0) nor exponentials(0) makes PE wait. The moved scores(1) line set the conflict off.

~~~diff
--- a/src/sdxl/cross.py
+++ b/src/sdxl/cross.py
@@ -80,7 +80,9 @@
     g.scores(0, q[0])
     g.maxima(0)
     g.exponentials(0)
-    q += g.queries(2, dve), g.queries(3, dve)
+    q.append(g.queries(2, dve))
+    pe.wait(*q[1])
+    q.append(g.queries(3, dve))
     s.ready(pe, pe.n, t["s_wcq"])
     for i in (2, 3, 1):
         g.scores(i, q[i])
~~~

The wait orders the DVE copy of queries(1) before the first matmul of queries(3) on bank 7, while queries(2) still runs ahead of it on bank 6. The conflict should vanish and the check should likely pass; a second fault behind it, in Tile's entry waits, is less likely.

~~~text
tile_stack_sdxl_openelm_qwen317.py: 41 modules, 1841 lines
Relative error of output 0 in the simulator: 4.930e-03
Relative error of output 1 in the simulator: 6.267e-03
Relative error of output 2 in the simulator: 7.393e-03
1 passed
~~~

## Why

In src/sdxl/plan.py the "cross" stage gives "queries" the banks (6, 7, 6, 7), so queries(1) and queries(3) both use bank 7, in pair3. DVE copies queries(1) out of that bank into cqT. The change to src/sdxl/cross.py moved scores(1, q[1]), whose pe.wait held PE for this copy, behind queries(3). The check then raised PsumBankConflict: PE's write for queries(3) against DVE instruction #90, with PE synchronized with DVE only through #87. The patch put pe.wait(*q[1]) between queries(2) and queries(3) and left the rest of the change in place; that run passed, which isolates the missing wait.

In these runs, the reuse of bank 7 by queries(3) held where a PE wait for the DVE copy of queries(1) stood ahead of it, and failed where that wait came only afterwards.

Read before the verdict: src/sdxl/plan.py:1-80, src/common/order.py:1-75, src/common/arena.py:1-60, src/sdxl/cross.py:1-76, src/common/softmax.py:1-30, src/openelm/plan.py:1-55, src/common/stream.py:1-60, src/schedule.py:12-72.
